# Will this change to a Trainium2 kernel pass its check?

The kernel runs 3 model parts in a row (wan, longf, mobilellm) on the 8 cores of one Trainium2 chip. It is written with Tile and Bass and kept as a source tree under src/, which a build step joins into one file. The check builds it, runs it in the instruction-level simulator with the race detector on, and compares the outputs with a reference. The source before the change passes.

## The change

~~~diff
--- a/src/common/attend.py
+++ b/src/common/attend.py
@@ -1,9 +1,16 @@
 from src.common.base import ACT, ALU, AX
 from src.common.warm import warm
+class Part:
+    def __init__(self, q, keys, values, out, masks=()):
+        self.q, self.keys, self.values, self.out, self.masks = q, keys, values, out, masks
+        self.width = 128 * len(values)
 class Unit:
-    def __init__(self, q, keys, values, out, store, masks=(), ready=None):
-        self.q, self.keys, self.values, self.out, self.store, self.masks, self.ready = q, keys, values, out, store, masks, ready
-        self.width = 128 * len(values)
+    def __init__(self, parts, store, ready=None):
+        self.parts, self.store, self.ready, at = parts, store, ready, 0
+        for part in parts:
+            part.at, part.cut = at, slice(at, at + part.width)
+            at += part.width
+        self.width = at
 def columns_of(k):
     return k.shape[1] if len(k.shape) == 2 else k.shape[1] * k.shape[2]
 class Attend:
@@ -25,23 +32,33 @@
             pe.after(*u.ready())
         if n >= self.back:
             pe.after(self.s.act, self.exped[n - self.back])
-        p, at = self.scores_at(n), 0
-        for k in u.keys:
-            width = columns_of(k)
-            masks = [(b, m) for b, m in u.masks if at <= 128 * b < at + width]
-            last = pe.engine.matmul(p[:, at:at + width], lhsT=u.q, rhs=k, start=True, stop=not masks)
-            for j, (b, m) in enumerate(masks):
-                last = pe.engine.matmul(p[:, 128 * b:128 * b + 128], lhsT=self.kit.sb["ident"][:], rhs=self.kit.sb[m][:], start=False, stop=j == len(masks) - 1)
-            at += width
+        for part in u.parts:
+            if part.at:
+                pe.after(pe, pe.did(last))
+            p, at = self.scores_at(n)[:, part.cut], 0
+            for k in part.keys:
+                width = columns_of(k)
+                masks = [(b, m) for b, m in part.masks if at <= 128 * b < at + width]
+                last = pe.engine.matmul(p[:, at:at + width], lhsT=part.q, rhs=k, start=True, stop=not masks)
+                for j, (b, m) in enumerate(masks):
+                    last = pe.engine.matmul(p[:, 128 * b:128 * b + 128], lhsT=self.kit.sb["ident"][:], rhs=self.kit.sb[m][:], start=False, stop=j == len(masks) - 1)
+                at += width
         self.scored[n] = pe.did(last)
-    def column(self, n, j):
-        return self.kit.sb["att_stat"][:, 4 * (n % 4) + j:4 * (n % 4) + j + 1]
+    def columns(self, n, what, j=0, count=1):
+        at = 6 * (n % 4) + 2 * what + j
+        return self.kit.sb["att_stat"][:, at:at + count]
     def top(self, n):
         dve, u = self.s.dve, self.units[n]
         dve.after(self.s.pe, self.scored[n])
         if n >= 4:
             dve.after(self.s.act, self.exped[n - 4])
-        self.topped[n] = dve.did(dve.engine.tensor_reduce(out=self.column(n, 0), in_=self.scores_at(n)[:, 0:u.width], axis=AX.X, op=ALU.max, negate=True))
+        p, parts = self.scores_at(n), u.parts
+        if len(parts) == 2 and parts[0].width == parts[1].width:
+            last = dve.engine.tensor_reduce(out=self.columns(n, 0, 0, 2), in_=p[:, 0:u.width].rearrange("p (a b) -> p a b", a=2), axis=AX.X, op=ALU.max, negate=True)
+        else:
+            for j, part in enumerate(parts):
+                last = dve.engine.tensor_reduce(out=self.columns(n, 0, j), in_=p[:, part.cut], axis=AX.X, op=ALU.max, negate=True)
+        self.topped[n] = dve.did(last)
     def exp(self, n):
         act, u = self.s.act, self.units[n]
         act.after(self.s.dve, self.topped[n])
@@ -49,7 +66,9 @@
             act.after(self.s.pe, self.turned[n - 3])
         if n >= 4:
             act.after(self.s.dve, self.ready[n - 4])
-        self.exped[n] = act.did(act.engine.activation(self.prob(n), self.scores_at(n)[:, 0:u.width], ACT.Exp, bias=self.column(n, 0), accum_out=self.column(n, 1)))
+        for j, part in enumerate(u.parts):
+            last = act.engine.activation(self.prob(n)[:, part.cut], self.scores_at(n)[:, part.cut], ACT.Exp, bias=self.columns(n, 0, j), accum_out=self.columns(n, 1, j))
+        self.exped[n] = act.did(last)
     def prob(self, n):
         return self.probs[:, n % 3, 0:self.units[n].width]
     def diagonal(self, n):
@@ -57,10 +76,14 @@
         dve.after(self.s.act, self.exped[n])
         if n >= 3:
             dve.after(self.s.pe, self.turned[n - 3])
-        dve.did(dve.engine.reciprocal(out=self.column(n, 2), in_=self.column(n, 1)))
+        count = len(self.units[n].parts)
+        dve.did(dve.engine.reciprocal(out=self.columns(n, 2, 0, count), in_=self.columns(n, 1, 0, count)))
         dve.after(dve)
-        diag = self.kit.sb["diag"][:, n % 3, :]
-        self.ready[n] = dve.did(dve.engine.tensor_scalar(out=diag, in0=self.kit.sb["ident"][:], scalar1=self.column(n, 2), scalar2=None, op0=ALU.mult))
+        for j in range(count):
+            last = dve.engine.tensor_scalar(out=self.diag(n, j), in0=self.kit.sb["ident"][:], scalar1=self.columns(n, 2, j), scalar2=None, op0=ALU.mult)
+        self.ready[n] = dve.did(last)
+    def diag(self, n, j):
+        return self.kit.sb["diag"][:, n % 3, j, :]
     def turn(self, n):
         pe, act, dve, u = self.s.pe, self.s.act, self.s.dve, self.units[n]
         pe.after(dve, self.ready[n])
@@ -69,10 +92,11 @@
             for line, count in self.emptied[n - back]:
                 pe.after(line, count)
         t, prob, ends = self.turned_at(n), self.prob(n), {}
-        for b in range(u.width // 128):
-            last = pe.engine.matmul(t[:, b * 128:(b + 1) * 128], lhsT=prob[:, b * 128:(b + 1) * 128], rhs=self.kit.sb["diag"][:, n % 3, :], start=True, stop=True)
-            if b == 3:
-                ends[512] = pe.did(last)
+        for j, part in enumerate(u.parts):
+            for b in range(part.at, part.at + part.width, 128):
+                last = pe.engine.matmul(t[:, b:b + 128], lhsT=prob[:, b:b + 128], rhs=self.diag(n, j), start=True, stop=True)
+                if b == 384:
+                    ends[512] = pe.did(last)
         ends[u.width] = self.turned[n] = ends.get(u.width) or pe.did(last)
         out = self.turns[:, n % 3, 0:u.width]
         split = [(act, 0, 512), (dve, 512, 1024)] if self.wide and n % 3 == 1 else [(act, 0, u.width)]
@@ -90,10 +114,10 @@
             pe.after(self.s.dve, self.freed[bank])
         for line, count in self.emptied[n]:
             pe.after(line, count)
-        blocks = len(u.values)
-        for b, v in enumerate(u.values):
-            rhs = self.turns[:, n % 3, b * 128:(b + 1) * 128]
-            last = pe.engine.matmul(u.out, lhsT=v, rhs=rhs, start=b == 0, stop=b == blocks - 1)
+        for part in u.parts:
+            for b, v in enumerate(part.values):
+                at = part.at + 128 * b
+                last = pe.engine.matmul(part.out, lhsT=v, rhs=self.turns[:, n % 3, at:at + 128], start=b == 0, stop=b == len(part.values) - 1)
         self.mixed[n] = pe.did(last)
         if u.store:
             self.s.dve.after(pe, self.mixed[n])
--- a/src/longf/attend.py
+++ b/src/longf/attend.py
@@ -1,24 +1,28 @@
-from src.common.attend import Attend, Unit
+from src.common.attend import Attend, Part, Unit
 from src.common.base import EXP_SET
 from src.common.exchange import scatter
 from src.common.lines import section
 from src.common.rows import OWN, pad
 from src.longf import config as C
 from src.longf.project import Parts
-def unit(kit, s, parts, n):
-    sb, (i, h) = kit.sb, divmod(n, 2)
+UNITS = [(0, (0, 1)), *((i, (h,)) for i in range(1, C.TILES - 1) for h in range(2)), (C.TILES - 1, (0, 1))]
+def part(kit, i, h):
+    sb, rows = kit.sb, slice(64 * h, 64 * h + 64)
     lo, hi = max(0, i - 1), min(C.TILES - 1, i + 1)
-    part, tile = slice(64 * h, 64 * h + 64), slice(128 * i, 128 * i + 128)
-    o = kit.bank(5 + i % 2)
     masks = [(0, "upper")] * (i > 0) + [(hi - lo, "lower")] * (i < C.TILES - 1)
+    return Part(
+        q=sb["l_q"][rows, 128 * i:128 * i + 128], keys=[sb["l_k"][rows, 128 * lo:128 * hi + 128]], values=[sb["l_v"][:, b, rows] for b in range(lo, hi + 1)],
+        out=kit.bank(bank_of(i))[rows, 0:128], masks=masks,
+    )
+def bank_of(i):
+    return 5 + i % 2
+def unit(kit, parts, n):
+    i, heads = UNITS[n]
     def store(dve):
-        out = C.slots(sb["l_mix"][:].rearrange("p (r u) -> p r u", u=OWN), i)
-        return dve.did(dve.engine.tensor_copy(out, o[:, 0:128].rearrange("p (r u) -> p r u", r=out.shape[1])))
-    return Unit(
-        q=sb["l_q"][part, tile], keys=[sb["l_k"][part, 128 * lo:128 * hi + 128]], values=[sb["l_v"][:, b, part] for b in range(lo, hi + 1)],
-        out=o[part, 0:128], store=store if h else None, masks=masks,
-        ready=None if h else lambda: parts.emptied["l_q", 0 if i < 2 else 1],
-    )
+        out = C.slots(kit.sb["l_mix"][:].rearrange("p (r u) -> p r u", u=OWN), i)
+        return dve.did(dve.engine.tensor_copy(out, kit.bank(bank_of(i))[:, 0:128].rearrange("p (r u) -> p r u", r=out.shape[1])))
+    ready = (lambda: parts.emptied["l_q", 0 if i < 2 else 1]) if 0 in heads else None
+    return Unit([part(kit, i, h) for h in heads], store if 1 in heads else None, ready)
 def run(kit):
     sb = kit.sb
     with section(kit, "longf pad") as s:
@@ -28,7 +32,7 @@
             kit.nc.scalar.preload_act_table_set(EXP_SET)
             parts = Parts(kit, s)
             parts.begin()
-            pipe = Attend(kit, s, [unit(kit, s, parts, n) for n in range(2 * C.TILES)], False, lambda n: 5 + n // 2 % 2, banks=(0, 1), step=parts.step)
+            pipe = Attend(kit, s, [unit(kit, parts, n) for n in range(len(UNITS))], False, lambda n: bank_of(UNITS[n][0]), banks=(0, 1), step=parts.step)
             pipe.run()
             parts.finish()
             pipe.finish(sb["l_q"], sb["l_k"], sb["l_v"], sb["upper"], sb["lower"])
--- a/src/mobilellm/attend.py
+++ b/src/mobilellm/attend.py
@@ -1,10 +1,12 @@
-from src.common.attend import Attend, Unit
+from src.common.attend import Attend, Part, Unit
 from src.common.exchange import deliver
 from src.common.lines import section
 from src.mobilellm import config as C
 from src.mobilellm.project import Tiles
-def place(n):
-    return (n // 2, n % 2, 5 + n // 2 % 2) if n < 8 else (n - 8, 2, 5 + n % 2)
+UNITS = [
+    ([(0, 0), (0, 1)], 5), ([(1, 0), (1, 1)], 6), ([(2, 0)], 5), ([(2, 1)], 5), ([(3, 0)], 6), ([(3, 1)], 6),
+    ([(0, 2), (1, 2)], 5), ([(2, 2)], 6), ([(3, 2)], 5),
+]
 def sends(kit, me):
     if me >= C.GROUPS:
         return None
@@ -13,27 +15,35 @@
         [(sb["m_mix_a_all"][:, me, :], sb["m_mix_a"][:, i, :]) for i in range(4)],
         [(sb["m_mix_b_all"][part, me // 2, :], sb["m_mix_b"][:, i, :]) for i in range(4)],
     ]
+def part(kit, i, h, out):
+    sb, rows = kit.sb, slice(64, 128) if h == 1 else slice(0, 64)
+    return Part(
+        q=sb["m_qk"][rows, i, 2 if h == 2 else 0, :], keys=[sb["m_qk"][rows, 0:i + 1, 1, :]], values=[sb["m_raw"][:, b, 256:320] for b in range(i + 1)],
+        out=out[rows, :], masks=[(i, "lower")],
+    )
 def unit(kit, s, tiles, n):
-    sb, (i, h, bank) = kit.sb, place(n)
-    part = slice(64, 128) if h == 1 else slice(0, 64)
-    o = kit.bank(bank)
+    (parts, bank), sb = UNITS[n], kit.sb
+    (i, h), (last, end) = parts[0], parts[-1]
+    o = [kit.bank(bank)[:, 128 * j:128 * j + 128] for j in range(2)]
     def store(dve):
-        out, src = (sb["m_mix_a"], o[:, 0:128]) if h == 1 else (sb["m_mix_b"], o[0:64, 0:128])
-        count = dve.did(dve.engine.tensor_copy(out[:, i, :], src))
-        if i == 3:
-            s.finish(dve, out, n=count)
-        return count
-    return Unit(
-        q=sb["m_qk"][part, i, 2 if h == 2 else 0, :], keys=[sb["m_qk"][part, 0:i + 1, 1, :]], values=[sb["m_raw"][:, b, 256:320] for b in range(i + 1)],
-        out=o[part, 0:128], store=store if h else None, masks=[(i, "lower")], ready=(lambda: (s.act, tiles.stored[i])) if h == 0 else None,
-    )
+        if h == 2:
+            out, count = sb["m_mix_b"], len(parts)
+            n = dve.did(dve.engine.tensor_copy(out[:, i:i + count, :], kit.bank(bank)[0:64, 0:128 * count].rearrange("p (a b) -> p a b", a=count)))
+        else:
+            out = sb["m_mix_a"]
+            n = dve.did(dve.engine.tensor_copy(out[:, i, :], o[0]))
+        if last == 3:
+            s.finish(dve, out, n=n)
+        return n
+    made = [part(kit, *p, o[j if h == 2 else 0]) for j, p in enumerate(parts)]
+    return Unit(made, store if end else None, (lambda: (s.act, tiles.stored[i])) if h == 0 else None)
 def run(kit):
     sb = kit.sb
     with deliver(kit, [sb["m_mix_a_all"][:], sb["m_mix_b_all"][:]], lambda me: sends(kit, me), C.GROUPS):
         with section(kit, "mobilellm attention") as s:
             tiles = Tiles(kit, s)
             tiles.begin()
-            pipe = Attend(kit, s, [unit(kit, s, tiles, n) for n in range(12)], False, lambda n: place(n)[2], [(2, 2)] * 3, banks=(0, 1), step=tiles.step)
+            pipe = Attend(kit, s, [unit(kit, s, tiles, n) for n in range(len(UNITS))], False, lambda n: UNITS[n][1], [(2, 2)] * 3, banks=(0, 1), step=tiles.step)
             pipe.run()
             tiles.finish()
             pipe.finish(sb["m_qk"], sb["m_raw"], sb["lower"])
--- a/src/mobilellm/project.py
+++ b/src/mobilellm/project.py
@@ -83,12 +83,12 @@
         self.rotate(1)
         self.add(1)
     def step(self, n, place):
+        if n in (0, 2) and place == "middle":
+            self.rotate(2 + n // 2)
         if n in (1, 3) and place == "middle":
-            self.rotate((n + 3) // 2)
-        if n in (2, 4) and place == "middle":
-            self.add(n // 2 + 1)
-        if n in (0, 2, 4) and place == "last":
-            self.turn(n // 2 + 1)
+            self.add(2 + n // 2)
+        if n in (0, 1, 3) and place == "last":
+            self.turn((1, 2, None, 3)[n])
     def finish(self):
         s, sb, ps = self.s, self.kit.sb, self.kit.ps
         s.finish(s.dve, sb["m_rstd"], sb["m_ra"], sb["m_rb"], sb["m_rot"], sb["m_cos2"], sb["m_sin2"], sb["m_yt"], sb["m_xt"], sb["m_raw"])
--- a/src/wan/attention.py
+++ b/src/wan/attention.py
@@ -1,4 +1,4 @@
-from src.common.attend import Attend, Unit
+from src.common.attend import Attend, Part, Unit
 from src.common.base import EXP_SET
 from src.common.exchange import scatter
 from src.common.lines import section
@@ -14,11 +14,11 @@
         if i == C.TILES - 1:
             s.finish(dve, sb[f"mix{h}"])
         return count
-    return Unit(
+    part = Part(
         q=sb["q_t"][:, h, i * 128:(i + 1) * 128], keys=[sb["k_own"][:, h, :], sb["k_oth"][:, h, :]],
-        values=[sb[v][:, b, head] for v in ("v_own", "v_oth") for b in range(4)],
-        out=o, store=store,
+        values=[sb[v][:, b, head] for v in ("v_own", "v_oth") for b in range(4)], out=o,
     )
+    return Unit([part], store)
 def run(kit):
     sb = kit.sb
     with scatter(kit, [(sb[f"mix_all{h}"][:], sb[f"mix{h}"][:]) for h in range(C.HEADS)], "R p S j -> S p R j"):
--- a/src/wan/plan.py
+++ b/src/wan/plan.py
@@ -26,7 +26,7 @@
     ("v_own", [128, TILES, G], BF, "w_qkv", "w_attn"), ("v_oth", [128, TILES, G], BF, "w_qkv", "w_attn"),
     ("q_t", [128, HEADS, 512], BF, "w_qkv", "w_attn"),
     ("prob_wide", [128, 3, 1024], BF, "w_attn", "w_attn"), ("prob_t_wide", [128, 3, 1024], BF, "w_attn", "w_attn"),
-    ("diag", [128, 3, 128], BF, "w_attn", "m_attn"), ("att_stat", [128, 16], F32, "w_attn", "m_attn"),
+    ("diag", [128, 3, 2, 128], BF, "w_attn", "m_attn"), ("att_stat", [128, 24], F32, "w_attn", "m_attn"),
     *((f"mix{h}", [128, 8, 64], BF, "w_attn", "w_mix") for h in range(3)), *((f"mix_all{h}", [128, 8, 64], BF, "w_attn", "w_o") for h in range(3)),
     ("x_own", [128, D], BF, "w_qkv", "w_o"), ("gate2", [128, D], BF, "w_attn", "w_o"), ("gate5", [128, D], BF, "w_attn", "l_o"),
     ("x1", [128, D], F32, "w_o", "w_co"), ("x1_b", [128, D], BF, "w_o", "w_o"), *((f"x1_t{c}", [128, 4, 128], BF, "w_o", "w_cq") for c in range(3)),
~~~

## Review

The diff rewrites Attend in src/common/attend.py so that one unit holds several parts with their own scores, statistics and diagonal. This read of its lines 1 to 80 before the change is to show how pe, act and dve wait on each other and where scores and turned tiles lie.

~~~text
$ cat -n src/common/attend.py | sed -n '1,80p'
1	from src.common.base import ACT, ALU, AX
2	from src.common.warm import warm
3	class Unit:
4	    def __init__(self, q, keys, values, out, store, masks=(), ready=None):
5	        self.q, self.keys, self.values, self.out, self.store, self.masks, self.ready = q, keys, values, out, store, masks, ready
6	        self.width = 128 * len(values)
7	def columns_of(k):
8	    return k.shape[1] if len(k.shape) == 2 else k.shape[1] * k.shape[2]
9	class Attend:
10	    def __init__(self, kit, s, units, wide, out_bank, heat=(), refill=(None, None), banks=(0, 1, 2), step=None):
11	        self.banks, self.step = banks, step or (lambda n, place: None)
12	        self.back = 2 if wide else len(banks)
13	        self.refill = refill
14	        self.kit, self.s, self.units, self.wide, self.out_bank, self.heat = kit, s, units, wide, out_bank, heat
15	        self.probs, self.turns = (kit.sb[name + "_wide" * wide] for name in ("prob", "prob_t"))
16	        self.scored, self.topped, self.exped, self.ready, self.turned, self.emptied, self.mixed = ({} for _ in range(7))
17	        self.freed = {}
18	    def scores_at(self, n):
19	        return self.kit.pair(n % 2) if self.wide else self.kit.bank(self.banks[n % self.back])
20	    def turned_at(self, n):
21	        return self.kit.pair(2) if self.wide else self.kit.bank(3 + n % 2)
22	    def scores(self, n):
23	        pe, u = self.s.pe, self.units[n]
24	        if u.ready:
25	            pe.after(*u.ready())
26	        if n >= self.back:
27	            pe.after(self.s.act, self.exped[n - self.back])
28	        p, at = self.scores_at(n), 0
29	        for k in u.keys:
30	            width = columns_of(k)
31	            masks = [(b, m) for b, m in u.masks if at <= 128 * b < at + width]
32	            last = pe.engine.matmul(p[:, at:at + width], lhsT=u.q, rhs=k, start=True, stop=not masks)
33	            for j, (b, m) in enumerate(masks):
34	                last = pe.engine.matmul(p[:, 128 * b:128 * b + 128], lhsT=self.kit.sb["ident"][:], rhs=self.kit.sb[m][:], start=False, stop=j == len(masks) - 1)
35	            at += width
36	        self.scored[n] = pe.did(last)
37	    def column(self, n, j):
38	        return self.kit.sb["att_stat"][:, 4 * (n % 4) + j:4 * (n % 4) + j + 1]
39	    def top(self, n):
40	        dve, u = self.s.dve, self.units[n]
41	        dve.after(self.s.pe, self.scored[n])
42	        if n >= 4:
43	            dve.after(self.s.act, self.exped[n - 4])
44	        self.topped[n] = dve.did(dve.engine.tensor_reduce(out=self.column(n, 0), in_=self.scores_at(n)[:, 0:u.width], axis=AX.X, op=ALU.max, negate=True))
45	    def exp(self, n):
46	        act, u = self.s.act, self.units[n]
47	        act.after(self.s.dve, self.topped[n])
48	        if n >= 3:
49	            act.after(self.s.pe, self.turned[n - 3])
50	        if n >= 4:
51	            act.after(self.s.dve, self.ready[n - 4])
52	        self.exped[n] = act.did(act.engine.activation(self.prob(n), self.scores_at(n)[:, 0:u.width], ACT.Exp, bias=self.column(n, 0), accum_out=self.column(n, 1)))
53	    def prob(self, n):
54	        return self.probs[:, n % 3, 0:self.units[n].width]
55	    def diagonal(self, n):
56	        dve = self.s.dve
57	        dve.after(self.s.act, self.exped[n])
58	        if n >= 3:
59	            dve.after(self.s.pe, self.turned[n - 3])
60	        dve.did(dve.engine.reciprocal(out=self.column(n, 2), in_=self.column(n, 1)))
61	        dve.after(dve)
62	        diag = self.kit.sb["diag"][:, n % 3, :]
63	        self.ready[n] = dve.did(dve.engine.tensor_scalar(out=diag, in0=self.kit.sb["ident"][:], scalar1=self.column(n, 2), scalar2=None, op0=ALU.mult))
64	    def turn(self, n):
65	        pe, act, dve, u = self.s.pe, self.s.act, self.s.dve, self.units[n]
66	        pe.after(dve, self.ready[n])
67	        back = 1 if self.wide else 2
68	        if n >= back:
69	            for line, count in self.emptied[n - back]:
70	                pe.after(line, count)
71	        t, prob, ends = self.turned_at(n), self.prob(n), {}
72	        for b in range(u.width // 128):
73	            last = pe.engine.matmul(t[:, b * 128:(b + 1) * 128], lhsT=prob[:, b * 128:(b + 1) * 128], rhs=self.kit.sb["diag"][:, n % 3, :], start=True, stop=True)
74	            if b == 3:
75	                ends[512] = pe.did(last)
76	        ends[u.width] = self.turned[n] = ends.get(u.width) or pe.did(last)
77	        out = self.turns[:, n % 3, 0:u.width]
78	        split = [(act, 0, 512), (dve, 512, 1024)] if self.wide and n % 3 == 1 else [(act, 0, u.width)]
79	        self.emptied[n] = []
80	        for line, lo, hi in split:
~~~

Lines 22-63 show scores freed by exped[n-back], att_stat reused after four units and prob and diag after three; the issue order and the output banks lie below line 80 and were not shown. Following the hunk at turn and mix, this read asks how emptied, freed, store and the step callback are ordered in the pipeline.

~~~text
$ cat -n src/common/attend.py | sed -n '80,150p'
80	        for line, lo, hi in split:
81	            if n >= 3:
82	                line.after(pe, self.mixed[n - 3])
83	            line.after(pe, ends[hi])
84	            copy = line.engine.activation(out[:, lo:hi], t[:, lo:hi], ACT.Copy) if line is act else line.engine.tensor_copy(out[:, lo:hi], t[:, lo:hi])
85	            self.emptied[n].append((line, line.did(copy)))
86	    def mix(self, n):
87	        pe, u = self.s.pe, self.units[n]
88	        bank = self.out_bank(n)
89	        if bank in self.freed:
90	            pe.after(self.s.dve, self.freed[bank])
91	        for line, count in self.emptied[n]:
92	            pe.after(line, count)
93	        blocks = len(u.values)
94	        for b, v in enumerate(u.values):
95	            rhs = self.turns[:, n % 3, b * 128:(b + 1) * 128]
96	            last = pe.engine.matmul(u.out, lhsT=v, rhs=rhs, start=b == 0, stop=b == blocks - 1)
97	        self.mixed[n] = pe.did(last)
98	        if u.store:
99	            self.s.dve.after(pe, self.mixed[n])
100	            self.freed[bank] = u.store(self.s.dve)
101	    def run(self):
102	        last = len(self.units) - 1
103	        for n in range(last + 4):
104	            for m in ([n] if self.back == 2 else [0, 1] if n == 0 else [n + 1]):
105	                if m <= last:
106	                    self.scores(m)
107	            if n == self.refill[0]:
108	                self.s.refill(self.s.pe, self.scored[n], self.refill[1])
109	            if n < len(self.heat):
110	                warm(self.kit, self.s, *self.heat[n])
111	            if 0 <= n - 1 <= last:
112	                self.exp(n - 1)
113	            if 0 <= n - 2 <= last:
114	                self.diagonal(n - 2)
115	            if n <= last:
116	                self.top(n)
117	            self.step(n, "middle")
118	            if 0 <= n - 2 <= last:
119	                self.turn(n - 2)
120	            if 0 <= n - 3 <= last:
121	                self.mix(n - 3)
122	            self.step(n, "last")
123	    def finish(self, *read):
124	        kit, s = self.kit, self.s
125	        s.finish(s.dve, kit.sb["att_stat"], kit.sb["diag"], *kit.ps, kit.sb["ident"], self.turns)
126	        s.finish(s.act, self.probs, self.turns, *kit.ps)
127	        s.finish(s.pe, self.probs, kit.sb["ident"], self.turns, *[kit.sb["heat"]] * bool(self.heat), *read)
~~~

The diff moves rotate, add and turn in step of src/mobilellm/project.py to other units, and the ready callback in src/mobilellm/attend.py reads tiles.stored. This read of lines 1 to 80 of the project file asks which waits, counts and buffers rotate, add, turn and stored carry.

~~~text
$ cat -n src/mobilellm/project.py | sed -n '1,80p'
1	from src.common.base import ACT, ALU, EXP_SET, ds
2	from src.common.warm import warm
3	SUMS = (2, 5, 6, 4)
4	class Tiles:
5	    def __init__(self, kit, s):
6	        self.kit, self.s = kit, s
7	        self.copied, self.summed, self.emptied, self.added, self.turned, self.stored = ({} for _ in range(6))
8	    def copy(self, i):
9	        kit, line = self.kit, self.s.act if i >= 2 else self.s.dve
10	        dst = kit.sb["m_xt"][:, :, 128 * i:128 * i + 128].rearrange("p f (r u) -> p r f u", r=2)
11	        src = kit.sb["m_yt"][:, 2 * i:2 * i + 2, :, :]
12	        self.copied[i] = (line, line.did(kit.nc.scalar.activation(dst, src, ACT.Copy) if line is self.s.act else kit.nc.vector.tensor_copy(dst, src)))
13	    def sums(self, i):
14	        kit, pe = self.kit, self.s.pe
15	        pe.after(*self.copied[i])
16	        for k in range(6):
17	            last = kit.nc.tensor.matmul(kit.bank(SUMS[i])[:, 0:320], lhsT=kit.sb["m_xt"][:, k, 128 * i:128 * i + 128], rhs=kit.sb["m_wqkv"][:, k, :], start=k == 0, stop=k == 5)
18	        self.summed[i] = pe.did(last)
19	    def columns(self):
20	        kit, pe, dve = self.kit, self.s.pe, self.s.dve
21	        p = kit.bank(3)[:, 0:4]
22	        for b in range(2):
23	            last = kit.nc.tensor.matmul(p[64 * b:64 * b + 64, :], lhsT=kit.sb["m_r_all"][:], rhs=kit.sb["ident_f"][0:8, b:8:2], start=True, stop=True)
24	        dve.after(pe, pe.did(last))
25	        self.s.act.after(dve, dve.did(kit.nc.vector.tensor_copy(kit.sb["m_rstd"][:], p)))
26	    def empty(self, i):
27	        kit, act = self.kit, self.s.act
28	        act.after(self.s.pe, self.summed[i])
29	        self.emptied[i] = act.did(kit.nc.scalar.activation(kit.sb["m_raw"][:, i, :], kit.bank(SUMS[i])[:, 0:320], ACT.Copy, scale=kit.sb["m_rstd"][:, i:i + 1]))
30	    def rotate(self, i):
31	        nc, sb, dve = self.kit.nc, self.kit.sb, self.s.dve
32	        heads = lambda x: x.rearrange("p (h e) -> p h e", h=4)
33	        x, a, b = heads(sb["m_raw"][:, i, 0:256]), heads(sb["m_ra"][:, i % 2, :]), heads(sb["m_rb"][:, i % 2, :])
34	        dve.after(self.s.act, self.emptied[i])
35	        dve.did(nc.vector.tensor_tensor(out=a, in0=x, in1=sb["m_cos2"][:, i, :].unsqueeze(1).to_broadcast([128, 4, 64]), op=ALU.mult))
36	        for half in range(2):
37	            to, frm = slice(32 * half, 32 * half + 32), slice(32 - 32 * half, 64 - 32 * half)
38	            sin = sb["m_sin2"][:, i, to].unsqueeze(1).to_broadcast([128, 4, 32])
39	            dve.did(nc.vector.tensor_tensor(out=b[:, :, to], in0=x[:, :, frm], in1=sin, op=ALU.mult))
40	    def add(self, i):
41	        nc, sb, dve = self.kit.nc, self.kit.sb, self.s.dve
42	        a, b = (sb[name][:, i % 2, :].rearrange("p (h e) -> p h e", h=4) for name in ("m_ra", "m_rb"))
43	        rot, twice = sb["m_rot"][:, i, :, :], lambda v: v[:, 3:4, :].to_broadcast([128, 2, 64])
44	        dve.after(dve)
45	        dve.did(nc.vector.tensor_tensor(out=rot[:, 0:2, :], in0=a[:, 0:2, :], in1=b[:, 0:2, :], op=ALU.add))
46	        dve.did(nc.vector.tensor_tensor(out=rot[:, 2:4, :], in0=twice(a), in1=twice(b), op=ALU.add))
47	        self.added[i] = dve.did(nc.vector.tensor_tensor(out=rot[:, 4:6, :], in0=a[:, 2:4, :], in1=b[:, 2:4, :], op=ALU.add))
48	    def turn(self, i):
49	        kit, pe, act = self.kit, self.s.pe, self.s.act
50	        pe.after(self.s.dve, self.added[i])
51	        if i:
52	            pe.after(act, self.stored[i - 1])
53	        p, flat = kit.bank16(7)[:, 0:384], kit.sb["m_rot"][:, i, :, :].rearrange("p h e -> p (h e)")
54	        for j in range(3):
55	            last = kit.nc.tensor.transpose(p[:, 128 * j:128 * j + 128], flat[:, 128 * j:128 * j + 128], kit.sb["ident"][:])
56	        act.after(pe, pe.did(last))
57	        self.stored[i] = act.did(kit.nc.scalar.activation(kit.sb["m_qk"][:, i, :, :], p.rearrange("p (a b) -> p a b", a=3), ACT.Copy))
58	    def residual(self):
59	        s, sb, pid = self.s, self.kit.sb, self.kit.pid_sp
60	        half = pid % 2
61	        for i in (1, 3):
62	            s.sp.after(*self.copied[i])
63	        parts = [(sb["m_yo"][:, lo:hi, :], sb["m_xt"][:, ds(at, hi - lo), ds(pid // 2 * 128, 128)]) for lo, hi, at in ((0, 2, half * 4), (2, 5, half * -2 + 2))]
64	        s.load("load_j", sb["m_yo"], parts, reads=[sb["m_xt"]])
65	    def begin(self):
66	        self.kit.nc.scalar.preload_act_table_set(EXP_SET)
67	        warm(self.kit, self.s, 5, 17)
68	        for i in range(4):
69	            self.copy(i)
70	        self.residual()
71	        self.s.refill(upto="m_send0")
72	        self.sums(0)
73	        self.columns()
74	        self.sums(1)
75	        self.sums(2)
76	        for i in range(3):
77	            self.empty(i)
78	        self.rotate(0)
79	        self.add(0)
80	        self.turn(0)
~~~

Lines 101-122 show scores at step n, exp n-1, diagonal and turn n-2, mix n-3, and project lines 48-57 show turn setting stored. Open hazards: units whose ready entry is not yet set, two parts in one score bank, and own-engine waits. Following kit.bank and kit.pair in attend.py lines 18-21, how are banks and tiles laid out?

~~~text
$ cat -n src/common/base.py | sed -n '1,60p'
1	from concourse import bass, mybir
2	BF, F32, U8 = mybir.dt.bfloat16, mybir.dt.float32, mybir.dt.uint8
3	ALU, ACT, AX = mybir.AluOpType, mybir.ActivationFunctionType, mybir.AxisListType
4	PE, DVE, SCALAR, POOL, SP = (
5	    mybir.EngineType.PE, mybir.EngineType.DVE, mybir.EngineType.Activation, mybir.EngineType.Pool, mybir.EngineType.SP,
6	)
7	CORES = 8
8	GROUPS = [list(range(CORES))]
9	EXP_SET = "natural_log_exp_and_others"
10	SIZE = {BF: 2, F32: 4, U8: 1}
11	def nbytes(shape, dtype):
12	    n = SIZE[dtype]
13	    for d in shape[1:]:
14	        n *= d
15	    return n
16	class Kit:
17	    def __init__(self, tc, ins, outs):
18	        self.tc, self.nc, self.ins, self.outs = tc, tc.nc, ins, outs
19	        self.sb, self.stream, self.turn, self.collected = None, None, 0, 0
20	    def bank(self, b):
21	        return self.ps[b // 2][:, (b % 2) * 512:(b % 2) * 512 + 512]
22	    def pair(self, p):
23	        return self.ps[p][:, :]
24	    def bank16(self, b):
25	        return self.bank(b).bitcast(BF)
26	def ds(start, size):
27	    return bass.ds(start, size)
~~~

The new scores loop issues pe.after(pe, pe.did(last)), and for a two-part unit exp, and top where the widths differ, mark only the last of two instructions with did, as diagonal does with its two tensor_scalar. Both names come from the section lines imported from src/common/lines.py. This read asks how did counts, how after turns a count into a wait, and what a self-wait does.

~~~text
$ cat -n src/common/lines.py | sed -n '1,80p'
1	from contextlib import contextmanager
2	class Line:
3	    def __init__(self, engine, sem):
4	        self.engine, self.sem, self.n = engine, sem, 0
5	    def did(self, inst, by=1):
6	        inst.then_inc(self.sem, by)
7	        self.n += by
8	        return self.n
9	    def after(self, line, n=None):
10	        self.engine.wait_ge(line.sem, line.n if n is None else n)
11	class Section:
12	    def __init__(self, kit):
13	        nc, sem = kit.nc, kit.sems
14	        self.kit, self.done, self.loaded, self.read, self.groups = kit, {}, {}, {}, {}
15	        self.pe, self.dve, self.act = Line(nc.tensor, sem["pe"]), Line(nc.vector, sem["dve"]), Line(nc.scalar, sem["act"])
16	        self.pool, self.sp = Line(nc.gpsimd, sem["pool"]), Line(nc.sync, sem["sp"])
17	    def finish(self, line, *tensors, n=None):
18	        self.done.setdefault((line.sem, line.n if n is None else n), []).extend(t[:] for t in tensors)
19	    def load(self, group, tensor, parts, engine=None, reads=()):
20	        engine = engine or self.kit.nc.sync
21	        sem = self.kit.sems[group]
22	        entry = self.groups.setdefault(group, [sem, 0, []])
23	        for dst, src in parts:
24	            engine.dma_start(out=dst, in_=src).then_inc(sem, 16)
25	            entry[1] += 16
26	        entry[2] += [tensor, *reads]
27	    def weights(self, name, line=None):
28	        stream = self.kit.stream
29	        slot = stream.slot(name)
30	        if slot in self.loaded:
31	            (line or self.pe).engine.wait_ge(stream.sems[slot], self.loaded[slot])
32	        return stream.get(name)
33	    def drop(self, name, line=None, n=None, hold=False):
34	        stream, line = self.kit.stream, line or self.pe
35	        self.read[stream.slot(name)] = (line, line.n if n is None else n)
36	        stream.release(name)
37	        if not hold:
38	            self.refill()
39	    def refill(self, line=None, n=None, upto=None):
40	        stream = self.kit.stream
41	        if line:
42	            self.sp.after(line, n)
43	        while (slot := stream.free(upto)) is not None:
44	            if slot in self.read:
45	                self.sp.after(*self.read[slot])
46	            self.loaded[slot] = stream.issue(self.loaded.get(slot, 0))
47	    def prefetch(self, count):
48	        stream = self.kit.stream
49	        for _ in range(count):
50	            slot = stream.free(None)
51	            self.loaded[slot] = stream.issue()
52	    def keep(self, *names):
53	        stream = self.kit.stream
54	        for name in names:
55	            self.read[stream.slot(name)] = (self.pe, self.pe.n)
56	    def close(self):
57	        stream = self.kit.stream
58	        for slot, (line, n) in self.read.items():
59	            if slot not in self.loaded:
60	                self.finish(line, stream.slots[slot], n=n)
61	        for line in (self.pe, self.dve, self.act, self.pool, self.sp):
62	            if line.n:
63	                self.done.setdefault((line.sem, line.n), [])
64	        for sem, n, tensors in self.groups.values():
65	            self.done.setdefault((sem, n), []).extend(t[:] for t in tensors)
66	        for slot, n in self.loaded.items():
67	            self.done.setdefault((stream.sems[slot], n), []).append(stream.slots[slot][:])
68	@contextmanager
69	def section(kit, name):
70	    s = Section(kit)
71	    with kit.tc.tile_critical(name=name, done=s.done):
72	        yield s
73	        s.close()
~~~

The diff renumbers the longf units (tile 0 becomes one unit, so tile 2 starts at unit 3 instead of 4) while src/longf/project.py, which provides parts.step and parts.emptied, is not in the diff. This read asks at which unit numbers step fills l_q, l_k and l_v and into which banks.

~~~text
$ cat -n src/longf/project.py | sed -n '1,80p'
1	from src.common.base import ACT
2	from src.longf import config as C
3	PARTS = ((0, 384), (384, 640))
4	def pieces(x, f, lo, hi):
5	    if lo == 0:
6	        yield 0, 128, x[:, :, f, C.MAIN:C.OWN]
7	        lo = 128
8	    yield lo, hi - lo, x[:, (lo - 128) // C.MAIN:(hi - 128) // C.MAIN, f, 0:C.MAIN]
9	class Parts:
10	    def __init__(self, kit, s):
11	        self.kit, self.s, self.w = kit, s, s.weights("l_qkv")
12	        self.emptied, self.copied, self.free = {}, {}, {}
13	    def copy(self, i):
14	        kit, dve = self.kit, self.s.dve
15	        src = C.slots(kit.sb["l_x"][:], i)
16	        out = kit.sb["l_xt"][:, :, 128 * i:128 * i + 128].rearrange("p f (r u) -> p r f u", r=src.shape[1])
17	        self.copied[i] = dve.did(kit.nc.vector.tensor_copy(out, src))
18	    def features(self, name, part, bank):
19	        kit, pe, act, a = self.kit, self.s.pe, self.s.act, int(name == "l_q")
20	        (lo, hi), p = PARTS[part], kit.bank(bank)
21	        for f in range(C.KT):
22	            for at, n, x in pieces(kit.sb["l_x"], f, lo, hi):
23	                last = kit.nc.tensor.matmul(p[:, at - lo:at - lo + n], lhsT=self.w[:, f, 1 - a, :], rhs=x, start=f == 0 and at == lo, stop=f == C.KT - 1, skip_group_check=True)
24	        act.after(pe, pe.did(last))
25	        bias = kit.sb["l_bq"][:] if a else kit.sb["l_vecs"][:, 1:2]
26	        out = kit.sb[name][:, lo:hi]
27	        n = act.did(kit.nc.scalar.activation(out, p[:, 0:hi - lo], ACT.Identity, scale=C.SCALE if a else 1.0, bias=bias))
28	        self.emptied[name, part] = self.free[bank] = (act, n)
29	    def values(self, i, bank):
30	        kit, pe, dve = self.kit, self.s.pe, self.s.dve
31	        p = kit.bank(bank)[:, 0:128]
32	        if bank in self.free:
33	            pe.after(*self.free[bank])
34	        pe.after(dve, self.copied[i])
35	        kit.nc.tensor.matmul(p, lhsT=kit.sb["ones_sq"][64:65, :], rhs=kit.sb["l_brow"][64:65, 0:128], start=True, stop=False)
36	        for f in range(C.KT):
37	            last = kit.nc.tensor.matmul(p, lhsT=kit.sb["l_xt"][:, f, 128 * i:128 * i + 128], rhs=self.w[:, f, 2, :], start=False, stop=f == C.KT - 1)
38	        dve.after(pe, pe.did(last))
39	        self.free[bank] = self.valued = (dve, dve.did(kit.nc.vector.tensor_copy(kit.sb["l_v"][:, i, :], p)))
40	    def begin(self):
41	        for i in range(2):
42	            self.copy(i)
43	        self.features("l_k", 0, 0)
44	        self.s.refill(self.s.pe)
45	        self.features("l_q", 0, 1)
46	        for i in range(2, C.TILES):
47	            self.copy(i)
48	        self.values(0, 2)
49	        self.values(1, 7)
50	        self.s.pe.after(*self.free[2])
51	    def step(self, n, place):
52	        if place != "last" or n > 4:
53	            return
54	        if n < 2:
55	            bank = (2, 7)[n]
56	            self.s.pe.after(*self.free[bank])
57	            self.features(("l_k", "l_q")[n], 1, bank)
58	        else:
59	            self.values(n, (2, 7, 2)[n - 2])
60	    def finish(self):
61	        s, sb = self.s, self.kit.sb
62	        s.keep("l_qkv")
63	        s.finish(s.dve, sb["l_v"], sb["l_xt"])
64	        s.finish(s.pe, sb["l_x"], sb["l_xt"], sb["ones_sq"], sb["l_brow"])
65	        s.finish(s.act, sb["l_k"], sb["l_q"], sb["l_vecs"], sb["l_bq"])
~~~

The longf project shows step filling part 1 of l_k and l_q at 0 and 1, ahead of unit 3, and tiles 2 to 4 of l_v at 2 to 4; base.py puts two banks of 512 columns in each pair; did counts completions, after is wait_ge. The diff enlarges diag and att_stat and changes Unit. Who else uses them, and which code places and sizes the plan?

~~~text
$ grep -rnE '"diag"|"att_stat"|Unit\(|Attend\(|"m_mix_[ab]"|"prob"|"prob_t"|m_qk"|TILES =|nbytes|LIMIT|BUDGET|def place|"l_mix"|kit\.ps|\.ps =' src
src/wan/down.py:19:    s.finish(s.pe, kit.sb["hid"], kit.ps[2])
src/wan/down.py:32:                s.finish(line, sb[f"part{half}"], kit.ps[2 * half])
src/wan/down.py:54:        s.finish(dve, sb["x2g"], y0, sb["x2"], sb["gate5"], kit.ps[2 * half + 1])
src/wan/norm.py:47:            s.finish(s.pe, sb["heat"], kit.ps[1])
src/wan/norm.py:85:        s.finish(pe, sb["x_half0"], sb["x_half1"], sb["ident"], sb["halves"], sb["mod_a_rows"], sb["heat"], kit.ps[2])
src/wan/norm.py:86:        s.finish(dve, sb["mod"], sb["vecs"], kit.ps[0], kit.ps[1], kit.ps[3])
src/wan/norm.py:87:        s.finish(act, kit.ps[1], kit.ps[0])
src/wan/cross.py:97:        s.finish(s.dve, sb["stat"], sb["diag4"], sb["cq"], *kit.ps)
src/wan/cross.py:98:        s.finish(s.act, sb["p2"], sb["p2_t"], *kit.ps)
src/wan/config.py:2:KT, HEADS, G, TILES = 12, 3, 384, 4
src/wan/output.py:16:            s.finish(dve, kit.ps[c // 2])
src/wan/output.py:23:            s.finish(act, kit.ps[(3 + c) // 2], sb[f"x1_t{c}"])
src/wan/cross_output.py:20:                s.finish(dve, kit.ps[c // 2])
src/wan/cross_output.py:44:                s.finish(line, sb[f"h2{k // 4}"], kit.ps[(3 + k) % 8 // 2])
src/wan/plan.py:29:    ("diag", [128, 3, 128], BF, "w_attn", "m_attn"), ("att_stat", [128, 16], F32, "w_attn", "m_attn"),
src/wan/mod.py:40:    s.finish(act, kit.ps[3])
src/wan/mod.py:44:    s.finish(dve, sb["vecs"], kit.ps[3])
src/wan/mod.py:52:    s.finish(s.dve, sb["mod_a"], sb["mod_a_row"], kit.ps[2])
src/wan/mod.py:72:            s.finish(s.dve, sb["mod_b"], sb["mod_b_row"], kit.ps[3])
src/wan/mod.py:92:        s.finish(dve, sb["mod"], sb["gate_rows"], sb["vecs"], kit.ps[2], kit.ps[3])
src/wan/up.py:43:        s.finish(act, sb["hid"], sb["vecs"], *kit.ps)
src/wan/attention.py:17:    return Unit(
src/wan/attention.py:27:            pipe = Attend(kit, s, [unit(kit, s, n) for n in range(C.HEADS * C.TILES)], True, lambda n: 6 + n % 2, HEAT, REFILL)
src/wan/memkv.py:23:    s.finish(s.act, kit.ps[2], kit.ps[3], sb["mem_t"])
src/wan/memkv.py:34:    s.finish(s.dve, sb["mk"], sb["g_ck"], kit.ps[3])
src/wan/qkv.py:49:    s.finish(s.dve, sb["raw"], sb["rope_a"], sb["rope_b"], sb["rot"], sb[gain], sb["cos2"], sb["sin2"], kit.ps[which])
src/wan/qkv.py:65:            s.finish(s.dve, sb["sum_row"], kit.ps[0])
src/wan/qkv.py:77:        s.finish(s.act, sb["v_own"], kit.ps[2])
src/wan/qkv.py:79:        s.finish(s.act, sb["memkv"], kit.ps[3])
src/wan/qkv.py:94:        s.finish(line, sb[name], kit.ps[(first_bank + h) // 2])
src/wan/qkv.py:108:            s.finish(s.act, sb["eps6"], kit.ps[3])
src/wan/qkv.py:119:            s.finish(s.act, sb["memkv"], kit.ps[3])
src/mobilellm/down.py:27:        s.finish(s.dve, kit.ps[3], sb["m_part_oth"])
src/mobilellm/down.py:29:def placed(kit, r):
src/mobilellm/down.py:47:                s.finish(line, sb["m_part"], kit.ps[0])
src/mobilellm/output.py:47:            s.finish(dve, kit.ps[1], kit.ps[2], kit.ps[3], sb["m_x1"])
src/mobilellm/output.py:49:            s.finish(pe, sb["m_mix_a_all"], sb["m_mix_b_all"], sb["m_yo"], sb["m_x1"], sb["m_sq"], sb["m_xg"], sb["ident"], sb["ident_f"], sb["ones_sq"], sb["heat"], *kit.ps)
src/mobilellm/project.py:57:        self.stored[i] = act.did(kit.nc.scalar.activation(kit.sb["m_qk"][:, i, :, :], p.rearrange("p (a b) -> p a b", a=3), ACT.Copy))
src/mobilellm/project.py:93:        s, sb, ps = self.s, self.kit.sb, self.kit.ps
src/mobilellm/project.py:95:        s.finish(s.act, sb["m_raw"], sb["m_yt"], sb["m_xt"], sb["m_rstd"], sb["m_qk"])
(81 lines in all)
~~~

Lines 65-80 of src/mobilellm/project.py end with turn(0) and have not shown sums(3) or empty(3), while the new step calls rotate(2) at unit 0 and rotate(3) at unit 2. This read asks where emptied[3] is set and what add(1) precedes.

~~~text
$ cat -n src/mobilellm/project.py | sed -n '76,105p'
76	        for i in range(3):
77	            self.empty(i)
78	        self.rotate(0)
79	        self.add(0)
80	        self.turn(0)
81	        self.sums(3)
82	        self.empty(3)
83	        self.rotate(1)
84	        self.add(1)
85	    def step(self, n, place):
86	        if n in (1, 3) and place == "middle":
87	            self.rotate((n + 3) // 2)
88	        if n in (2, 4) and place == "middle":
89	            self.add(n // 2 + 1)
90	        if n in (0, 2, 4) and place == "last":
91	            self.turn(n // 2 + 1)
92	    def finish(self):
93	        s, sb, ps = self.s, self.kit.sb, self.kit.ps
94	        s.finish(s.dve, sb["m_rstd"], sb["m_ra"], sb["m_rb"], sb["m_rot"], sb["m_cos2"], sb["m_sin2"], sb["m_yt"], sb["m_xt"], sb["m_raw"])
95	        s.finish(s.act, sb["m_raw"], sb["m_yt"], sb["m_xt"], sb["m_rstd"], sb["m_qk"])
96	        s.finish(s.pe, sb["m_r_all"], sb["ident_f"], sb["m_xt"], sb["m_wqkv"], sb["m_rot"])
~~~

In src/mobilellm/project.py lines 81-84 set emptied[3] in begin, ahead of unit 0, and add(1) waits on dve itself, so add(0) is complete before rotate(2) rewrites m_ra and m_rb. The grep was cut at 40 lines and did not show the placing code. Following diag in src/wan/plan.py: which code allocates the plan, and with what limit?

~~~text
$ grep -rnE 'nbytes\(|tile_pool|alloc|capacity|assert |raise |\.tile\(|psum|PSUM|"m_attn"|plan import|STEPS|PHASES' src
src/wan/bias.py:13:def bias_row(kit, psum, name, lo=0, n=384):
src/wan/bias.py:20:    kit.nc.tensor.matmul(psum, lhsT=kit.sb["ones_sq"][row:row + 1, :], rhs=rhs, start=True, stop=False)
src/wan/plan.py:29:    ("diag", [128, 3, 128], BF, "w_attn", "m_attn"), ("att_stat", [128, 16], F32, "w_attn", "m_attn"),
src/wan/mod.py:13:def partial(kit, s, names, per, blocks, psum):
src/wan/mod.py:18:            last = kit.nc.tensor.matmul(psum[:, b:b + 1], lhsT=w, rhs=kit.sb["cond"][:, k:k + 1], start=k == 0, stop=k == 2)
src/wan/mod.py:22:def rows_out(kit, s, cols, psum, rows, psum_out):
src/wan/mod.py:25:    s.dve.did(nc.vector.tensor_copy(cols, psum))
src/wan/mod.py:28:        last = nc.tensor.transpose(psum_out[:, 128 * i:128 * i + 128], cols[:, 12 * i:12 * i + 12], kit.sb["ident_f"][:])
src/wan/mod.py:30:    s.dve.did(nc.vector.tensor_copy(rows, psum_out.rearrange("p (a f) -> p a f", a=parts)))
src/wan/mod.py:31:def add_up(kit, s, rows, psum):
src/wan/mod.py:32:    return s.pe.did(kit.nc.tensor.matmul(psum, lhsT=rows, rhs=kit.sb["halves"][:], start=True, stop=True))
src/wan/mod.py:57:def apply_first(kit, s, psum):
src/wan/mod.py:59:    add_up(kit, s, sb["mod_a_rows"][:, 0, :], psum)
src/wan/mod.py:61:    s.dve.did(nc.vector.tensor_tensor(out=sb["mod"][:, 0:24], in0=psum, in1=sb["vecs"][:, 0:24], op=ALU.add))
src/wan/mod.py:78:        psum = kit.bank(7)[:, 0:48]
src/wan/mod.py:80:            add_up(kit, s, sb["mod_b_rows"][:, i, :], psum[:, 24 * i:24 * i + 24])
src/wan/mod.py:84:            out=order(sb["mod"][:, 24:72], "t i"), in0=order(psum, "i t"), in1=order(sb["vecs"][:, 24:72], "t i"), op=ALU.add))
src/wan/wide.py:28:def turn(kit, s, c, src, psum):
src/wan/wide.py:31:        last = kit.nc.tensor.transpose(psum[:, j * 128:(j + 1) * 128], src[:, k * 128:(k + 1) * 128], kit.sb["ident"][:])
src/wan/wide.py:35:def blocks(psum, n=4):
src/wan/wide.py:36:    return psum[:, 0:128 * n].rearrange("p (a b) -> p a b", a=n)
src/wan/weights.py:26:    assert all(isinstance(x, Load) for x in out)
src/wan/memkv.py:5:def project(kit, s, name, psum):
src/wan/memkv.py:6:    bias_row(kit, psum, f"b_{name}")
src/wan/memkv.py:10:            last = kit.nc.tensor.matmul(psum, lhsT=kit.sb["mem_t"][:, 6 * i + k, :], rhs=w[:, k, :], start=False, stop=i == 1 and k == 5)
src/wan/memkv.py:24:def keys(kit, s, psum):
src/wan/memkv.py:27:    project(kit, s, "ck", psum)
src/wan/memkv.py:30:    n = s.act.did(nc.scalar.activation(sb["square"][:, 0:C.G], psum, ACT.Square, accum_out=sb["ssq"][:, 8:9]))
src/wan/memkv.py:33:    s.dve.did(nc.vector.tensor_tensor(out=sb["mk"][:], in0=psum, in1=sb["g_ck"][:], op=ALU.mult))
src/wan/memkv.py:35:def values(kit, s, psum):
src/wan/memkv.py:36:    project(kit, s, "cv", psum)
src/wan/memkv.py:38:    return s.act.did(kit.nc.scalar.activation(kit.sb["memkv"][:, 3:6, :], psum.rearrange("p (a b) -> p a b", a=3), ACT.Copy))
src/wan/memkv.py:39:def turn(kit, s, psum, diag):
src/wan/memkv.py:42:        last = nc.tensor.matmul(psum[:, h * 128:(h + 1) * 128], lhsT=sb["mk"][:, h * 128:(h + 1) * 128], rhs=diag, start=True, stop=True)
src/wan/memkv.py:45:    return s.act.did(nc.scalar.activation(sb["memkv"][:, 0:3, :], psum.rearrange("p (a b) -> p a b", a=3), ACT.Copy))
src/wan/qkv.py:8:def project(kit, s, name, i, psum):
src/wan/qkv.py:10:    bias_row(kit, psum, f"b_{name}")
src/wan/qkv.py:13:        last = kit.nc.tensor.matmul(psum, lhsT=h, rhs=w[k // 6][:, k % 6, :], start=False, stop=k == C.KT - 1)
src/wan/qkv.py:19:def rotate(kit, s, which, i, psum, gain):
src/wan/qkv.py:24:    act.did(nc.scalar.activation(sb["square"][:, 0:C.G], psum, ACT.Square, accum_out=sb["ssq"][:, at:at + 1]))
(79 lines in all)
~~~

That grep was cut at 40 of 79 lines, all under src/wan, and did not show the placing code. The enlarged diag and att_stat are still open. Following the plan rows of src/wan/plan.py into src/main.py, the file that the joined kernel starts from: where do the tensors get their addresses, and against which size?

~~~text
$ grep -rnE . src/main.py
1:from src import schedule
2:from src.mobilellm import config as mobilellm
3:from src.wan import config as wan
4:def input_shard_spec():
5:    return {**wan.SPEC, **mobilellm.SPEC}
6:def tile_stack_wan_longf_mobilellm_kernel(tc, ins, outs):
7:    schedule.run(tc, ins, outs)
~~~

src/main.py calls schedule.run at line 7 and did not show addresses or a size. Following that call into src/schedule.py, this read asks how the plan rows become tensors and which sizes bound diag and att_stat from w_attn to m_attn.

~~~text
$ cat -n src/schedule.py | sed -n '1,80p'
1	from contextlib import ExitStack
2	from src import landing
3	from src.common import consts
4	from src.common.arena import Arena
5	from src.common.base import BF, EXP_SET, POOL, SP, Kit
6	from src.common.exchange import collect, on_rank0
7	from src.common.lines import section
8	from src.common.stream import Stream
9	from src.longf import attend as l_attend, down as l_down, enter as l_enter, output as l_output, plan as l_plan, up as l_up
10	from src.longf import weights as l_weights
11	from src.mobilellm import attend as m_attend, down as m_down, enter as m_enter, output as m_output, plan as m_plan
12	from src.mobilellm import up as m_up, weights as m_weights
13	from src.wan import attention as w_attention, bias as w_bias, cross, cross_output, down, mod, norm, output, plan as w_plan, qkv, up
14	from src.wan import weights as w_weights
15	from src.wan.tokens import own, rows_of
16	FIRST, LAST = w_plan.STAGES[0], m_plan.STAGES[-1]
17	GROUPS_OF_LOADS = ("load_a", "load_c0", "load_x0", "load_x1", "load_b", "load_c", "load_d", "load_e", "load_f", "load_g", "load_h", "load_i", "load_j")
18	def join_loads(first, second, third):
19	    at = [load.name for load in second].index("l_down0")
20	    return first + second[:at] + third[:1] + second[at:] + third[1:]
21	def begin(kit):
22	    sb, sync = kit.sb, kit.nc.sync
23	    with section(kit, "loads") as s:
24	        mod.load(kit, s)
25	        norm.load(kit, s, 0, sync, kit.pid_sp)
26	        s.prefetch(2)
27	        norm.load(kit, s, 1, sync, kit.pid_sp)
28	        s.prefetch(2)
29	        w_bias.load(kit, s, sync)
30	        norm.load_rope(kit, s, sync, kit.pid_sp)
31	        s.load("load_b", sb["mem"], [(sb["mem"][:], kit.ins["wan_mem"][:, :])], sync)
32	        consts.load_pick(kit, s, sync, kit.pid_sp)
33	        consts.load_halves(kit, s, kit.nc.scalar)
34	def late_loads(kit):
35	    with section(kit, "late loads") as s:
36	        w_bias.load_late(kit, s, kit.nc.scalar)
37	        s.load("load_e", kit.sb["x_own"], own(kit.sb["x_own"], kit.ins["wan_x"], kit.pid_act), kit.nc.scalar)
38	def wan_layer(kit):
39	    nc = kit.nc
40	    consts.build(kit)
41	    begin(kit)
42	    norm.measure(kit)
43	    norm.run(kit)
44	    norm.rope_tables(kit)
45	    qkv.queries(kit)
46	    qkv.keys(kit)
47	    mod.second(kit)
48	    qkv.values(kit)
49	    qkv.turned_keys(kit)
50	    qkv.turned_queries(kit)
51	    late_loads(kit)
52	    mod.spread(kit)
53	    w_attention.run(kit)
54	    with section(kit, "cross gain") as s:
55	        w_bias.load_gain(kit, s)
56	    output.run(kit)
57	    cross.run(kit)
58	    cross_output.run(kit)
59	    with section(kit, "longf loads") as s:
60	        l_enter.load(kit, s, nc.sync)
61	    up.run(kit)
62	    down.send(kit, 0)
63	    down.keep_own(kit, 0)
64	    l_enter.vectors(kit)
65	    l_enter.hand_over(kit, lambda s: down.ahead(kit, s))
66	    down.send(kit, 1)
67	    return collect_half(kit, 0)
68	def longf_layer(kit):
69	    nc = kit.nc
70	    nc.scalar.preload_act_table_set(EXP_SET)
71	    l_attend.run(kit)
72	    down.keep_own(kit, 1, ("l_qkv",))
73	    y0_hi = collect_half(kit, 1)
74	    with section(kit, "mobilellm loads") as s:
75	        m_enter.load(kit, s, nc.scalar)
76	    l_output.run(kit)
77	    m_enter.tables(kit)
78	    l_up.run(kit)
79	    m_enter.fold_attention(kit)
80	    with m_enter.spread(kit):
~~~

src/schedule.py line 4 imports Arena from src/common/arena.py but lines 1-80 did not show placement or size, so the room for the larger diag and att_stat stays open. From the new pe self-wait and the unmarked first of two DVE or ACT instructions: what do docs say on completion order and row or column groups sharing a bank?

~~~text
$ grep -rnE '[Rr]ow.?group|tile_position|in.order|same (PSUM )?bank|[Cc]oncurrent(ly)?|out of order|complete[sd]? in|[Cc]olumn.?group' docs
(library or docs, not printed)
~~~

The docs grep pointed to 01-tensor-engine-tiling.md line 152 (different row tiles must not use one PSUM bank at once), 02-psum.md line 210 (matmuls complete in program order, with a reservation for different tiles, whose estimated ends can leave that order; the ScalarE and VectorE queues are FIFO) and 01-tensor-engine.md line 458 (one increment on the last of several concurrent matmuls is sound). That supports the self-wait between parts. Arena room was not shown and stays open. Does the changed kernel pass the check?

## Verdict

1. The change packs two heads or tiles into one score bank and renumbers units.
2. Row tiles: heads used separate banks (attend.py 18-19). Now two row halves write one bank; the new pe.after(pe, pe.did(last)) completes the first part before the second starts.
3. Bank reuse: scores(n) still waits for exped[n-2] (26-27), turn for emptied[n-2], in wan for emptied[n-1] (67-70), mix for freed[bank] (89-90). Two parts share one unit's waits.
4. Statistics: six columns times four slots fill 24; lines 42-43 and 50-51 still guard reuse. The first unmarked ACT or DVE instruction precedes the marked one in a FIFO queue; that its completion is covered is likely.
5. mobilellm: turn(1), turn(2), turn(3) come at the end of steps 0, 1, 3, before scores of units 1, 2, 4. emptied[3] is set in begin (82). add(1) and add(2) wait on dve (44), so rotate(2) and rotate(3) overwrite m_ra and m_rb after their readers.
6. longf: step gives l_k and l_q part 1 at 0 and 1 (project.py 54-57), before unit 3. values(2), values(3), values(4) come at 2, 3, 4, before mix at 4, 6, 8; ready in turn orders PE behind those DVE copies.
7. Open: diag grows 768 to 1536 bytes and att_stat 64 to 96 per partition; the arena was not read. Room is likely. The row-tile sharing weighs most and is guarded.

Forecast: passes.

## The check

~~~text
tile_stack_wan_longf_mobilellm.py: 50 modules, 2332 lines
Relative error of output 0 in the simulator: 2.557e-03
Relative error of output 1 in the simulator: 4.870e-03
Relative error of output 2 in the simulator: 6.203e-03
1 passed
~~~

## What the pass rests on

The check passed with the two-part bank as written, but the output does not show why. The strongest candidate is the self-wait in scores of src/common/attend.py, since the docs forbid different row tiles in one bank at once. Which lines of the library check for matmuls of different row tiles, or for PE order inside one bank?

~~~text
$ grep -rnE 'row.?(tile|group|grp)|tile_position|same PSUM bank|[Rr]aceCondition|PSUM_COLLISION' lib/concourse
(library or docs, not printed)
~~~

The grep pointed to lib/concourse/race_detector.pyi, lines 44 to 48, where a PsumBankConflict is named for matmuls of different row tiles. What exactly counts as a conflict there?

~~~text
$ cat -n lib/concourse/race_detector.pyi | sed -n '36,110p'
(library or docs, not printed)
~~~

Lines 44 to 49 of race_detector.pyi name as a PsumBankConflict two matmuls from different row tiles that write one bank within one 32-partition quadrant, but do not say whether a full-height matmul between them, as the mask with ident is, excuses the pair. What do the docs say on that case and on the order that is required?

~~~text
$ grep -rnE 'PsumBankConflict|[Dd]ifferent row|[Ff]ull.height|row tiles?|1004|disjoint row|share no row' docs
(library or docs, not printed)
~~~

The docs grep showed 01-tensor-engine.md line 433 and 02-tile.md line 171: by the first, unordered writes from two row tiles to the same bank and quadrant collide; by the second, in a tile_critical section with done=, the kernel itself has to put matmuls from two row tiles in order where they share a PSUM bank, by waiting or by draining inside the section. It did not show whether a mask matmul between them excuses the pair. Does the race detector report the two heads when the self-wait alone goes and its increment stays?

In scores, the second part of a two-head unit multiplies from rows 64 to 127 of the PE array into the PSUM bank that the first part, from rows 0 to 63, has just filled. The columns differ, but row tiles may run at once, and race_detector.pyi speaks of one bank within one 32-partition quadrant, which both parts write. The self-wait makes the first part complete before the second starts. Without it a PsumBankConflict should be raised at the second score matmul of longf unit 0, the earliest two-part unit, although a full-height mask matmul stands between.

~~~diff
--- a/src/common/attend.py
+++ b/src/common/attend.py
@@ -34,7 +34,7 @@
             pe.after(self.s.act, self.exped[n - self.back])
         for part in u.parts:
             if part.at:
-                pe.after(pe, pe.did(last))
+                pe.did(last)
             p, at = self.scores_at(n)[:, part.cut], 0
             for k in part.keys:
                 width = columns_of(k)
~~~

The build should succeed and the simulator should stop with PsumBankConflict, a data race between two PE matmuls from different row tiles into one score bank, in the scores loop of src/common/attend.py during the longf attention.

~~~text
tile_stack_wan_longf_mobilellm.py: 50 modules, 2332 lines
E   concourse.bass_interp.WorkerRaceCondition: Worker process crashed during simulation: 1 (exit code 1), 2 (exit code 1), 3 (exit code 1), 4 (exit code 1), 5 (exit code 1), 6 (exit code 1), 7 (exit code 1), 8 (exit code 1)
E   Worker 1 raised bass_rust.PsumBankConflict: PSUM bank conflict (core 0): PE WRITE(ps0) and the earlier PE WRITE(ps0) both use PSUM bank 0, partitions 0-31, and nothing orders them: the earlier instruction is PE instruction #1475 and engine PE is only synchronized with PE instructions through #1467. PSUM collision: two Tensor Engine matmuls from different row tiles (stationary operands at SBUF partitions 0 and 64, tiling mode 64x128) write the same PSUM bank quadrant (partitions 0-127 and 0-127) without ordering. The PE array runs different row tiles of one tiling mode concurrently; on trn2 this is NRT error 1004 (PSUM_COLLISION) at 4 or more fp32 columns per matmul and silently wrong sums at 1-2 columns. Order the two with a semaphore wait, or put them on different banks. (neuron-cc's scheduler fences such pairs, in a pass concourse does not run; Tile serializes the accesses to each PSUM bank.)
E   Prior Instruction I-4185 :  PE Matmult wait:S[act]>=122 out=[dt.float32@ps0_set:[[1024, 128], [1, 256]]] in=[dt.bfloat16@timed_kernel/l_k_217_set:[[640, 64], [1, 256]], dt.bfloat16@timed_kernel/l_q_218_set:[[640, 64], [1, 128]]] start_tensor_calc=True stop_tensor_calc=False tile_size=(64, 128) tile_position=(0, 0)  layer=timed_kernel
E   Current Instruction I-4187 :  PE Matmult out=[dt.float32@ps0_set+256:[[1024, 128], [1, 256]]] in=[dt.bfloat16@timed_kernel/l_k_217_set+40960:[[640, 64], [1, 256]], dt.bfloat16@timed_kernel/l_q_218_set+40960:[[640, 64], [1, 128]]] start_tensor_calc=True stop_tensor_calc=False tile_size=(64, 128) tile_position=(64, 0)  layer=timed_kernel
E   Prior WRITE AP: PhysicalAccessPattern(ap=[[1024, 128], [1, 256]], offset=0, dtype=dt.float32, dynamic_ap_info=None, memref='ps0', memsetref='ps0_set', shape_register=None, bass_ap=None)
E   Current WRITE AP: PhysicalAccessPattern(ap=[[1024, 128], [1, 256]], offset=256, dtype=dt.float32, dynamic_ap_info=None, memref='ps0', memsetref='ps0_set', shape_register=None, bass_ap=None)
E   Prior Instruction Traceback:
E     File "test_sim_stack_wan_longf_mobilellm.py", line 1161, in test_tile_stack_wan_longf_mobilellm
E       _rtest()
E     File "test_sim_stack_wan_longf_mobilellm.py", line 867, in test_tile_stack_wan_longf_mobilellm
E       _ret = tile_stack_wan_longf_mobilellm_kernel(tc, ins, outs)
E     File "src/main.py:7, in tile_stack_wan_longf_mobilellm_kernel
E       schedule__run(tc, ins, outs)
E     File "src/schedule.py:118, in schedule__run
E       y0_hi = schedule__longf_layer(kit)
E     File "src/schedule.py:71, in schedule__longf_layer
E       longf_attend__run(kit)
E     File "src/longf/attend.py:36, in longf_attend__run
E       pipe.run()
E     File "src/common/attend.py:130, in run
E       self.scores(m)
E     File "src/common/attend.py:42, in scores
E       last = pe.engine.matmul(p[:, at:at + width], lhsT=part.q, rhs=k, start=True, stop=not masks)
E   Current Instruction Traceback:
E     File "test_sim_stack_wan_longf_mobilellm.py", line 1161, in test_tile_stack_wan_longf_mobilellm
E       _rtest()
E     File "test_sim_stack_wan_longf_mobilellm.py", line 867, in test_tile_stack_wan_longf_mobilellm
E       _ret = tile_stack_wan_longf_mobilellm_kernel(tc, ins, outs)
E     File "src/main.py:7, in tile_stack_wan_longf_mobilellm_kernel
E       schedule__run(tc, ins, outs)
E     File "src/schedule.py:118, in schedule__run
E       y0_hi = schedule__longf_layer(kit)
E     File "src/schedule.py:71, in schedule__longf_layer
E       longf_attend__run(kit)
E     File "src/longf/attend.py:36, in longf_attend__run
E       pipe.run()
E     File "src/common/attend.py:130, in run
E       self.scores(m)
E     File "src/common/attend.py:42, in scores
E       last = pe.engine.matmul(p[:, at:at + width], lhsT=part.q, rhs=k, start=True, stop=not masks)
E   (The other workers' errors are in this exception's `raised`, and on stderr.)
1 failed
~~~

## Why

In scores of src/common/attend.py, the two heads of longf unit 0 now fill one bank of ps0 at different columns, from PE rows 0 to 63 and 64 to 127. The self-wait pe.after(pe, pe.did(last)), on the pe semaphore, makes the first head's matmuls complete before the second head's begin. The changed kernel passed; with that wait removed and its increment kept, worker 1 raised PsumBankConflict between the two heads' score matmuls, although a mask matmul is issued between them. The runs do not isolate the other waits, the renumbered steps or the room for the larger diag and att_stat. For the two heads of longf tile 0, separate score banks held before the change and one bank with the self-wait held after it, while one bank with PE issue order alone failed.

Read before the verdict: src/common/attend.py:1-80, src/common/attend.py:80-150, src/mobilellm/project.py:1-80, src/common/base.py:1-60, src/common/lines.py:1-80, src/longf/project.py:1-80, src/mobilellm/project.py:76-105, src/schedule.py:1-80.
